# Will this change to a Trainium2 kernel pass its check?

The kernel runs 3 model parts in a row (gte, moonl, ernie) on the 8 cores of one Trainium2 chip. It is written with Tile and Bass and kept as a source tree under src/, which a build step joins into one file. The check builds it, runs it in the instruction-level simulator with the race detector on, and compares the outputs with a reference. The source before the change passes.

## The change

~~~diff
--- a/src/common/exchange.py
+++ b/src/common/exchange.py
@@ -1,10 +1,12 @@
 from src.common.kit import CORES
 GROUPS = [list(range(CORES))]
-def exchange(kit, moves, lane="a"):
+def exchange(kit, moves, lane="a", behind=None):
     with kit.tc.collective(replica_groups=GROUPS, shared_outs=[m[1] for m in moves], sems=len(moves), stream=lane) as cc:
         incs = []
         for (kind, out, src, pattern, sizes), sem in zip(moves, cc.sems):
             incs.append(cc.remote_dma_broadcast_einops(out, src, remote_sem=sem, sizes=sizes, **{kind: pattern}))
+            if behind:
+                kit.late.append((cc.triggers[-1], behind))
         for (_, out, _, _, _), sem, inc in zip(moves, cc.sems, incs):
             cc.wait_inc(sem, inc, acquire=[out])
 def gather(out, src):
--- a/src/common/kit.py
+++ b/src/common/kit.py
@@ -10,7 +10,7 @@
 class Kit:
     def __init__(self, tc, ins, outs, arena):
         self.tc, self.nc, self.ins, self.outs, self.arena = tc, tc.nc, ins, outs, arena
-        self.turns = {}
+        self.turns, self.late = {}, []
         self.marks = {}
     def turn(self, name):
         self.turns[name] = self.turns.get(name, -1) + 1
--- a/src/gte/finish.py
+++ b/src/gte/finish.py
@@ -1,7 +1,6 @@
 from src.common.exchange import exchange, gather
 from src.common.ffn import add_shares
 from src.common.kit import Alu
-from src.common.order import wait_for
 from src.common.transpose import columns_to_rows
 from src.gte.config import SPAN, SPANS
 from src.gte.output import norm
@@ -13,9 +12,8 @@
         norm(kit, y, None, x, s, "gte_g_m", "gte_b_m")
 def send(kit):
     rows = kit.sb("gte_y_tok")
-    (copy,) = columns_to_rows(kit, rows[:], kit.sb("gte_y")[:], 3)
-    wait_for(kit, copy, kit.marks["moonl_queries"])
+    columns_to_rows(kit, rows[:], kit.sb("gte_y")[:], 3)
     every = kit.sb("gte_y_all")
-    exchange(kit, [gather(every[:], rows[:])], "out")
+    exchange(kit, [gather(every[:], rows[:])], "out", behind="moonl_queries")
     kit.nc.sync.dma_start(out=kit.outs[0][:, :].rearrange("(i r) d -> i r d", r=8), in_=every[:])
 
--- a/src/gte/load.py
+++ b/src/gte/load.py
@@ -37,21 +37,23 @@
         ps = kit.ps(6 + c, [P, 8, TOKENS], BF16)
         for s in range(8):
             nc.tensor.transpose(ps[:, s, :], rep[:, c, s, :], kit.mats["ident"][:TOKENS, :TOKENS])
-        copy(out[:, c, :], ps[:].rearrange("p s i -> p (s i)"))
-    nc.scalar.copy(kit.sb("gte_cs_own")[:], out[:, :, bass.ds(kit.half_act * QUERIES, QUERIES)])
+        copy(out[:, c, :].rearrange("p (i s) -> p i s", s=8), ps[:].rearrange("p s i -> p i s"))
+        nc.scalar.copy(kit.sb("gte_cs_own")[:, c, :].rearrange("p (s i) -> p s i", s=4), ps[:, bass.ds(kit.half_act * 4, 4), :])
 def bias_columns(kit):
     ps = kit.ps(7, [P, 4], BF16)
     kit.nc.tensor.transpose(ps[:], kit.sb("gte_bias_rows")[:], kit.mats["ident"][:4, :4])
     kit.nc.vector.tensor_copy(kit.sb("gte_bias")[:], ps[:])
 def columns(kit, tile):
-    nc, rows = kit.nc, kit.sb(f"gte_rows{tile}")
+    nc, rows, cols = kit.nc, kit.sb(f"gte_rows{tile}"), kit.sb("gte_cols")
     ps = kit.ps(tile % 2, [P, TILES, P], BF16)
     for k in range(TILES):
         nc.tensor.transpose(ps[:, k, :], rows[:].rearrange("t (p k) -> t k p", k=TILES)[:, k, :], kit.mats["ident"])
-    copy = nc.scalar.copy if tile % 2 else nc.vector.tensor_copy
-    out = kit.sb("gte_cols")[:].rearrange("p k (s i) -> p k s i", s=8)
-    for k in range(0, TILES, 3):
-        copy(out[:, k : k + 3, :, 16 * tile : 16 * tile + 16], ps[:, k : k + 3, :].rearrange("p k (i s) -> p k s i", s=8))
+    for k, copy in ((0, nc.vector.tensor_copy), (3, nc.scalar.copy)):
+        copy(cols[:, k : k + 3, tile * P : (tile + 1) * P], ps[:, k : k + 3, :])
+def half_columns(kit, tile):
+    src = kit.sb("gte_cols")[:, :, tile * P : (tile + 1) * P].rearrange("p k (i s) -> p k s i", s=8)
+    out = kit.sb("gte_cols_own")[:].rearrange("p k (s i) -> p k s i", s=4)[:, :, :, 16 * tile : 16 * tile + 16]
+    kit.nc.scalar.copy(out, src[:, :, bass.ds(kit.half_act * 4, 4), :])
 def own_columns(kit):
     nc, bias, w, x = kit.nc, kit.sb("gte_bias_v"), (kit.sb("gte_w_o"), kit.sb("gte_w_o_rest")), kit.sb("gte_x")
     ps = kit.ps(3, [P, 2, GROUPS], BF16)
--- a/src/gte/plan.py
+++ b/src/gte/plan.py
@@ -1,5 +1,5 @@
 from src.common.kit import BF16, F32, P
-from src.common.stages import G_ATT, G_END, G_FFN, G_OUT, G_QKV, LOAD, M_ATT, M_OUT
+from src.common.stages import G_ATT, G_END, G_FFN, G_OUT, G_QKV, LOAD, M_OUT, M_QKV
 from src.gte.config import ALL, COLS, GROUPS, HEADS, KEY_TILES, QUERIES, SPAN, SPANS, TILES, TOKENS, WIDTH
 def bufs(buf):
     weights = [buf(f"gte_w_{w}", (P, TILES, COLS), BF16, LOAD, G_ATT) for w in ("k", "q", "v")]
@@ -17,7 +17,7 @@
         ]
     return weights + spans + [
         *(buf(f"gte_rows{tile}", (P, WIDTH), BF16, LOAD, G_QKV) for tile in range(KEY_TILES)),
-        buf("gte_cols", (P, TILES, ALL), BF16, LOAD, G_ATT),
+        buf("gte_cols", (P, TILES, ALL), BF16, LOAD, G_QKV),
         buf("gte_x_tok", (TOKENS, WIDTH), BF16, LOAD, G_ATT),
         buf("gte_x", (P, TILES, TOKENS), BF16, G_ATT, G_OUT),
         buf("gte_cs_tok", (TOKENS, 2, 8, 32), BF16, LOAD, G_QKV),
@@ -30,8 +30,9 @@
         buf("gte_bias_v", (P, 2, GROUPS), BF16, G_ATT, G_ATT),
         buf("gte_x_plus", (P, TILES, TOKENS), F32, G_ATT, G_OUT),
         buf("gte_half", (P, 2), F32, LOAD, G_ATT),
-        buf("gte_raw0", (P, 1, QUERIES), BF16, G_QKV, G_QKV),
-        buf("gte_raw1", (P, 1, QUERIES), BF16, G_QKV, G_QKV),
+        *(buf(f"gte_raw_k{i}", (P, 2, P), BF16, G_QKV, G_QKV) for i in range(2)),
+        *(buf(f"gte_raw_q{i}", (P, 1, QUERIES), BF16, G_QKV, G_QKV) for i in range(2)),
+        buf("gte_cols_own", (P, TILES, QUERIES), BF16, G_QKV, G_QKV),
         buf("gte_k", (P, 2, ALL), BF16, G_QKV, G_ATT),
         buf("gte_v", (P, KEY_TILES, COLS), BF16, G_QKV, G_ATT),
         buf("gte_q", (P, HEADS, QUERIES), BF16, LOAD, G_ATT),
@@ -50,7 +51,7 @@
         buf("gte_x1", (P, TILES, TOKENS), F32, G_OUT, G_END),
         buf("gte_sum2", (P, TILES, TOKENS), F32, G_FFN, G_END),
         buf("gte_y", (P, TILES, TOKENS), BF16, G_END, M_OUT),
-        buf("gte_y_tok", (TOKENS, WIDTH), BF16, M_ATT, M_OUT),
-        buf("gte_y_all", (TOKENS, 8, WIDTH), BF16, M_ATT, M_OUT),
+        buf("gte_y_tok", (TOKENS, WIDTH), BF16, M_QKV, M_OUT),
+        buf("gte_y_all", (TOKENS, 8, WIDTH), BF16, M_QKV, M_OUT),
     ]
 
--- a/src/gte/qkv.py
+++ b/src/gte/qkv.py
@@ -1,43 +1,49 @@
-import concourse.bass as bass
 from concourse.mybir import EngineType
 from src.common.kit import Act, P
 from src.common.rope import turn
 from src.gte.config import COLS, HEADS, KEY_TILES, QUERIES, TILES, place
-from src.gte.load import angles, bias_columns, columns
-PIECES = (("k", 0, 0), ("k", 1, 0), ("k", 0, 1), ("k", 1, 1), ("q", 0, 0), ("q", 1, 0))
-def _project(kit, n):
-    (which, tile, half), nc, cols = PIECES[n], kit.nc, kit.sb("gte_cols")
-    w, ps, column = kit.sb(f"gte_w_{which}"), kit.ps(2 + n % 2, [P, 1, QUERIES]), 2 * (which == "k") + tile
-    own = bass.ds(kit.half_pe * QUERIES, QUERIES) if which == "q" else slice(half * QUERIES, (half + 1) * QUERIES)
+from src.gte.load import angles, bias_columns, columns, half_columns
+def _keys(kit, n):
+    nc, cols, w, raw = kit.nc, kit.sb("gte_cols"), kit.sb("gte_w_k"), kit.sb(f"gte_raw_k{n % 2}")
+    ps = kit.ps(2 + n % 2, [P, 2, P])
+    for tile in range(2):
+        for k in range(TILES):
+            nc.tensor.matmul(ps[:, tile, :], lhsT=w[:, k, 64 * tile : 64 * tile + P], rhs=cols[:, k, n * P : (n + 1) * P], start=k == 0, stop=k == TILES - 1)
+        nc.scalar.activation(raw[:, tile, :], ps[:, tile, :], Act.Identity, bias=kit.sb("gte_bias")[:, 2 + tile : 3 + tile])
+def _turn_keys(kit, n):
+    at = slice(n * P, (n + 1) * P)
+    turn(kit, kit.sb(f"gte_raw_k{n % 2}")[:], kit.mats["gte_swap"], kit.sb("gte_cs")[:, :, at], 4 + n % 2, (f"turn_one{n % 2}", f"turn_two{n % 2}"),
+         [(slice(0, P), kit.sb("gte_k")[:, :, at])])
+def _values(kit, n):
+    nc, cols, w = kit.nc, kit.sb("gte_cols"), kit.sb("gte_w_v")
+    ps = kit.ps(6 + n % 2, [P, COLS])
     for k in range(TILES):
-        nc.tensor.matmul(ps[:, 0, :], lhsT=w[:, k, 64 * tile : 64 * tile + P], rhs=cols[:, k, own], start=k == 0, stop=k == TILES - 1)
-    nc.scalar.activation(kit.sb(f"gte_raw{n % 2}")[:], ps[:], Act.Identity, bias=kit.sb("gte_bias")[:, column : column + 1])
-def _turn(kit, n):
-    which, tile, half = PIECES[n]
-    if which == "k":
-        writes = [(slice(0, P), kit.sb("gte_k")[:, tile : tile + 1, half * QUERIES : (half + 1) * QUERIES])]
-        cs = kit.sb("gte_cs")[:, :, half * QUERIES : (half + 1) * QUERIES]
-    else:
-        writes = [(place(h)[1], kit.sb("gte_q")[place(h)[1], h : h + 1, :]) for h in range(HEADS) if place(h)[0] == tile]
-        cs = kit.sb("gte_cs_own")
-    turn(kit, kit.sb(f"gte_raw{n % 2}")[:], kit.mats["gte_swap"], cs, 4 + n % 2, (f"turn_one{n % 2}", f"turn_two{n % 2}"), writes)
-def _values(kit, tile):
-    nc, cols, w = kit.nc, kit.sb("gte_cols"), kit.sb("gte_w_v")
-    ps = kit.ps(tile % 2, [P, COLS])
+        nc.tensor.matmul(ps[:], lhsT=cols[:, k, n * P : (n + 1) * P], rhs=w[:, k, :], start=k == 0, stop=k == TILES - 1)
+    nc.vector.tensor_copy(kit.sb("gte_v")[:, n, :], ps[:])
+def _queries(kit, tile):
+    nc, cols, w = kit.nc, kit.sb("gte_cols_own"), kit.sb("gte_w_q")
+    ps = kit.ps(2 + (KEY_TILES + tile) % 2, [P, 1, QUERIES])
     for k in range(TILES):
-        nc.tensor.matmul(ps[:], lhsT=cols[:, k, tile * P : (tile + 1) * P], rhs=w[:, k, :], start=k == 0, stop=k == TILES - 1)
-    nc.scalar.copy(kit.sb("gte_v")[:, tile, :], ps[:])
+        nc.tensor.matmul(ps[:, 0, :], lhsT=w[:, k, 64 * tile : 64 * tile + P], rhs=cols[:, k, :], start=k == 0, stop=k == TILES - 1)
+    nc.scalar.activation(kit.sb(f"gte_raw_q{tile}")[:], ps[:], Act.Identity, bias=kit.sb("gte_bias")[:, tile : tile + 1])
+def _turn_queries(kit, tile):
+    writes = [(place(h)[1], kit.sb("gte_q")[place(h)[1], h : h + 1, :]) for h in range(HEADS) if place(h)[0] == tile]
+    n = (KEY_TILES + tile) % 2
+    turn(kit, kit.sb(f"gte_raw_q{tile}")[:], kit.mats["gte_swap"], kit.sb("gte_cs_own"), 4 + n, (f"turn_one{n}", f"turn_two{n}"), writes)
 def qkv(kit):
     with kit.tc.manual_schedule(engines={EngineType.PE, EngineType.Activation, EngineType.DVE}):
         angles(kit)
-        for tile in range(KEY_TILES):
-            columns(kit, tile)
         bias_columns(kit)
-        _project(kit, 0)
-        for n in range(len(PIECES)):
-            if n + 1 < len(PIECES):
-                _project(kit, n + 1)
-            _turn(kit, n)
-            if n < KEY_TILES:
-                _values(kit, n)
+        for n in range(KEY_TILES):
+            columns(kit, n)
+            if n:
+                _turn_keys(kit, n - 1)
+            _keys(kit, n)
+            half_columns(kit, n)
+            _values(kit, n)
+        _queries(kit, 0)
+        _turn_keys(kit, KEY_TILES - 1)
+        _queries(kit, 1)
+        for tile in range(2):
+            _turn_queries(kit, tile)
 
--- a/src/schedule.py
+++ b/src/schedule.py
@@ -1,6 +1,7 @@
 from src.common.arena import Arena, Buf
 from src.common.consts import const_bufs, consts, set_consts, warm
 from src.common.kit import BF16, Kit
+from src.common.order import wait_for
 from src.common.scratch import scratch_bufs
 from src.common.stages import E_END
 from src.common.stream import Stream, weight
@@ -37,11 +38,11 @@
     kit = Kit(tc, ins, outs, Arena(tc, stack, bufs))
     kit.vec, kit.tables, kit.stream = vec, Tables(kit), Stream(kit)
     stage = Stages(kit)
-    kit.half_pe, kit.half_act = tc.nc.tensor.partition_id() // 4, tc.nc.scalar.partition_id() // 4
+    kit.half_act = tc.nc.scalar.partition_id() // 4
     kit.me = tc.nc.gpsimd.partition_id()
     kit.half = kit.me // 4
     (ident, swaps), (tiles, angles) = consts(kit), gte_load.tokens(kit)
-    stage.stream(None, ident, angles, tiles, gte_load.projection(kit, "k"), gte_load.biases(kit), swaps, gte_load.projection(kit, "q"), gte_load.projection(kit, "v"))
+    stage.stream(None, ident, angles, tiles[:1], gte_load.projection(kit, "k"), gte_load.biases(kit), tiles[1:2], gte_load.projection(kit, "v"), swaps, tiles[2:], gte_load.projection(kit, "q"))
     kit.me_sync = tc.nc.sync.partition_id()
     stage.fence()
     kit.tables.switch(EXP_LN)
@@ -67,12 +68,12 @@
     stage("moonl latents", moonl_qkv.normed, moonl_qkv.latents)
     stage.fence()
     stage("ernie keys", ernie_cache.transposes(2, 4), warm_up(6))
+    stage("gte send", gte_finish.send)
     stage.fence()
     stage("moonl heads", moonl_qkv.heads)
     stage.fence()
     stage("moonl attention", moonl_attention.attention)
     stage.fence()
-    stage("gte send", gte_finish.send)
     stage.stream("moonl_queries", *weights("ernie", "q"))
     stage("warm", warm_up(6))
     stage("moonl output", moonl_output.output)
@@ -93,6 +94,8 @@
     stage("ernie ffn", ernie_ffn.ffn, warm_up(6))
     stage.fence()
     stage("ernie finish", ernie_finish.finish)
+    for inst, mark in kit.late:
+        wait_for(kit, inst, kit.marks[mark])
 def weights(layer, *names):
     return [f"{layer}_w_{n}" for n in names]
 def warm_up(count):
~~~

## Review

The diff moves the gte send stage before the moonl heads and adds a late loop that calls wait_for after the last stage in src/schedule.py, before the function weights. How are the stages around the send ordered, and where does the function that holds the loop end?

~~~text
$ cat -n src/schedule.py | sed -n '28,107p'
28	from src.moonl import output as moonl_output
29	from src.moonl import plan as moonl_plan
30	from src.moonl import qkv as moonl_qkv
31	VECTORS = (("gte_g_a", 768), ("gte_b_a", 768), ("gte_g_m", 768), ("gte_b_m", 768), ("moonl_g_a", 1024), ("moonl_g_c", 256),
32	           ("moonl_g_m", 1024), ("ernie_g_a", 1024), ("ernie_g_m", 1024))
33	def run(tc, ins, outs, stack):
34	    vec = Vectors(VECTORS)
35	    bufs = const_bufs(Buf, E_END) + scratch_bufs(Buf) + vec.bufs(Buf, E_END)
36	    bufs += gte_plan.bufs(Buf) + moonl_plan.bufs(Buf) + ernie_plan.bufs(Buf)
37	    kit = Kit(tc, ins, outs, Arena(tc, stack, bufs))
38	    kit.vec, kit.tables, kit.stream = vec, Tables(kit), Stream(kit)
39	    stage = Stages(kit)
40	    kit.half_pe, kit.half_act = tc.nc.tensor.partition_id() // 4, tc.nc.scalar.partition_id() // 4
41	    kit.me = tc.nc.gpsimd.partition_id()
42	    kit.half = kit.me // 4
43	    (ident, swaps), (tiles, angles) = consts(kit), gte_load.tokens(kit)
44	    stage.stream(None, ident, angles, tiles, gte_load.projection(kit, "k"), gte_load.biases(kit), swaps, gte_load.projection(kit, "q"), gte_load.projection(kit, "v"))
45	    kit.me_sync = tc.nc.sync.partition_id()
46	    stage.fence()
47	    kit.tables.switch(EXP_LN)
48	    stage("gte prepare", set_consts, warm_up(8))
49	    stage.fence()
50	    stage("gte small", gte_load.clear, gte_load.load_own, moonl_load.clear, vec.load, moonl_load.load, ernie_load.load)
51	    stage.stream(None, gte_load.output_weight(kit), *weights("gte", "gate", "up", "down"), *weights("moonl", "kv", "lift", "q", "o", "gate", "up", "down"))
52	    stage("gte qkv", gte_qkv.qkv)
53	    stage("gte attention", gte_attention.attention)
54	    stage.fence()
55	    stage("prepare", turn_vectors, gte_load.own_columns)
56	    stage.fence()
57	    stage("gte output", gte_output.output)
58	    stage("prepare", moonl_load.turn_weight, moonl_load.prepare, ernie_load.prepare, warm_up(8))
59	    stage.fence()
60	    stage("gte ffn", gte_ffn.ffn)
61	    stage.stream("gte_ffn", "ernie_keys", *weights("ernie", "k", "v"))
62	    stage.fence()
63	    stage("ernie keys", ernie_cache.transposes(0, 2))
64	    stage.fence()
65	    stage("gte finish", gte_finish.finish)
66	    stage.stream("gte_finish1", "ernie_vals")
67	    stage("moonl latents", moonl_qkv.normed, moonl_qkv.latents)
68	    stage.fence()
69	    stage("ernie keys", ernie_cache.transposes(2, 4), warm_up(6))
70	    stage.fence()
71	    stage("moonl heads", moonl_qkv.heads)
72	    stage.fence()
73	    stage("moonl attention", moonl_attention.attention)
74	    stage.fence()
75	    stage("gte send", gte_finish.send)
76	    stage.stream("moonl_queries", *weights("ernie", "q"))
77	    stage("warm", warm_up(6))
78	    stage("moonl output", moonl_output.output)
79	    stage("ernie keys", ernie_cache.transposes(4, 6), warm_up(4))
80	    stage.fence()
81	    stage("moonl ffn", moonl_ffn.ffn)
82	    stage.stream("moonl_ffn", ernie_load.output_weight(kit, 0), ernie_load.output_weight(kit, 1))
83	    stage.fence()
84	    stage("moonl finish", moonl_finish.first)
85	    stage.stream("moonl_finish0", *weights("ernie", "gate", "up", "down"))
86	    stage("ernie qkv", ernie_qkv.normed, ernie_qkv.queries_and_keys, ernie_qkv.values)
87	    stage.fence()
88	    stage("ernie attention", ernie_attention.attention)
89	    stage("ernie output", ernie_output.output)
90	    stage.fence()
91	    stage("moonl send", moonl_finish.second, moonl_finish.send)
92	    stage.fence()
93	    stage("ernie ffn", ernie_ffn.ffn, warm_up(6))
94	    stage.fence()
95	    stage("ernie finish", ernie_finish.finish)
96	def weights(layer, *names):
97	    return [f"{layer}_w_{n}" for n in names]
98	def warm_up(count):
99	    return lambda kit: warm(kit, count, 7)
100	def turn_vectors(kit):
101	    kit.vec.turn(kit, 3)
102	class Stages:
103	    def __init__(self, kit):
104	        self.kit = kit
105	    def __call__(self, name, *parts):
106	        with self.kit.nc.named_scope(name.replace(" ", "_")):
107	            for part in parts:
~~~

The send now follows the ernie key transposes of line 69 and precedes the fence of line 70; the function ends at line 95, and the fence body lies below line 107. The diff passes a cc.triggers entry to wait_for after all stages. Where are wait_for, marks, fences and half_pe defined and used in src?

~~~text
$ grep -rnE 'wait_for|marks|priority|half_pe|triggers|def fence|def stream|add_dep|lane=|exchange\(|manual_schedule' src
src/gte/output.py:14:                kit.marks.setdefault("gte_output", mm)
src/gte/output.py:20:        exchange(kit, [gather(kit.sb(f"gte_x1_all{s}")[:], half[:])], "ab"[s])
src/gte/finish.py:4:from src.common.order import wait_for
src/gte/finish.py:17:    wait_for(kit, copy, kit.marks["moonl_queries"])
src/gte/finish.py:19:    exchange(kit, [gather(every[:], rows[:])], "out")
src/gte/attention.py:39:    with kit.tc.manual_schedule(engines={EngineType.PE}):
src/gte/attention.py:54:    exchange(kit, [scatter(kit.sb("gte_mix_recv")[:], kit.sb("gte_mix")[:])], "a")
src/gte/attention.py:56:    exchange(kit, [scatter(kit.sb("gte_mix_rest_recv")[:], kit.sb("gte_mix_rest")[:])], "b")
src/gte/ffn.py:14:        exchange(kit, [scatter(kit.sb(f"gte_recv{s}")[:], part[:])], "ab"[s])
src/gte/qkv.py:11:    own = bass.ds(kit.half_pe * QUERIES, QUERIES) if which == "q" else slice(half * QUERIES, (half + 1) * QUERIES)
src/gte/qkv.py:31:    with kit.tc.manual_schedule(engines={EngineType.PE, EngineType.Activation, EngineType.DVE}):
src/ernie/output.py:12:    exchange(kit, [gather(kit.sb("ernie_x1_all")[:], x1[:])])
src/ernie/ffn.py:25:    exchange(kit, [gather(kit.sb("ernie_recv")[:], part[:])])
src/moonl/output.py:20:        exchange(kit, [gather(kit.sb(f"moonl_h2_all{s}")[:], h2[:])], "ab"[s])
src/moonl/finish.py:17:    exchange(kit, [gather(every[:], rows[:])], "out")
src/moonl/attention.py:30:    with kit.tc.manual_schedule(engines={EngineType.PE}):
src/moonl/attention.py:42:    exchange(kit, [scatter(kit.sb("moonl_mix_recv")[:], out[:])])
src/moonl/ffn.py:14:        exchange(kit, [scatter(kit.sb(f"moonl_recv{s}")[:], part[:])], "ab"[s])
src/moonl/qkv.py:17:        exchange(kit, [gather(kit.sb(f"moonl_h_all{half}")[:], h[:, 4 * half : 4 * half + 4, :].rearrange("p t n -> p (t n)"))], lane)
src/moonl/qkv.py:33:    exchange(kit, [gather(kit.sb("moonl_lat_all")[:], lat[:]), gather(kit.sb("moonl_k_rot_all")[ROPED], k_rot)])
src/moonl/qkv.py:42:            kit.marks.setdefault("moonl_queries", mm)
src/moonl/qkv.py:72:    with kit.tc.manual_schedule(engines={EngineType.PE}):
src/schedule.py:40:    kit.half_pe, kit.half_act = tc.nc.tensor.partition_id() // 4, tc.nc.scalar.partition_id() // 4
src/schedule.py:109:    def fence(self):
src/schedule.py:111:    def stream(self, gate, *loads, queue=None):
src/schedule.py:116:            return self.kit.stream.window(f"stream_{gate}", flat, self.kit.marks.get(gate), queue)
src/common/kit.py:14:        self.marks = {}
src/common/stream.py:2:from src.common.order import wait_for
src/common/stream.py:20:            wait_for(self.kit, section, gate)
src/common/order.py:8:def wait_for(kit, later, earlier):
src/common/ffn.py:12:                kit.marks.setdefault(f"{cfg.name}_ffn", mm)
src/common/ffn.py:28:        kit.marks.setdefault(name, mm)
src/common/exchange.py:3:def exchange(kit, moves, lane="a"):
~~~

The grep placed wait_for at src/common/order.py:8, the mark moonl_queries at src/moonl/qkv.py:42, and half_pe in lines that the diff removes. Hazards to work: a trigger gated on a later PE instruction may block its queue; gte_cols order and layout. What does wait_for do to the two instructions?

~~~text
$ cat -n src/common/order.py | sed -n '1,20p'
1	from concourse import mybir
2	_DATA = mybir.DependencyReason.DATA
3	SYNC = mybir.DependencyInfo(mybir.DependencyClass.Sync, _DATA)
4	NO_SYNC = mybir.DependencyInfo(mybir.DependencyClass.NoSync, _DATA)
5	def _inst(x):
6	    inner = getattr(x, "ins", None)
7	    return inner if hasattr(inner, "name") else x
8	def wait_for(kit, later, earlier):
9	    kit.tc.add_manual_dep(_inst(later), _inst(earlier).name, SYNC)
10	def issue_behind(kit, later, earlier):
11	    kit.tc.add_manual_dep(_inst(later), _inst(earlier).name, NO_SYNC)
~~~

The same grep placed the mark at src/moonl/qkv.py:42, exchanges at 17 and 33, and a PE manual schedule at 72. Which exchanges and PE instructions come before the marked matmul, on which lanes, and which inputs does that matmul wait on?

~~~text
$ cat -n src/moonl/qkv.py | sed -n '8,87p'
8	def normed(kit):
9	    x, h, rstd = kit.sb("gte_y"), kit.sb("moonl_h"), kit.sb("rstd0")[:, :TOKENS]
10	    squares = kit.sb("square0")[:, : OF_GTE * TOKENS].rearrange("p (t n) -> p t n", n=TOKENS)
11	    own = x[:, :, FIRST:]
12	    kit.nc.vector.tensor_tensor(out=squares, in0=own, in1=own, op=Alu.mult)
13	    inverse_rms(kit, rstd, squares, [source(t) for t in range(TILES)], WIDTH, EPS, 0)
14	    gain = kit.vec.col("moonl_g_a")
15	    scale(kit, h[:], own, gain, rstd, "ffn_act0")
16	    for half, lane in enumerate("bc"):
17	        exchange(kit, [gather(kit.sb(f"moonl_h_all{half}")[:], h[:, 4 * half : 4 * half + 4, :].rearrange("p t n -> p (t n)"))], lane)
18	def latents(kit):
19	    nc, w, h, lat, raw = kit.nc, kit.sb("moonl_w_kv"), kit.sb("moonl_h"), kit.sb("moonl_lat"), kit.sb("moonl_raw_k")
20	    ps, rot = kit.ps(1, [P, 2, TOKENS]), kit.ps(2, [P, 1, TOKENS])
21	    project(kit, ps, TILES, lambda k, m: w[:, k, m * P : (m + 1) * P], lambda k: h[:, k, :])
22	    for k in range(TILES):
23	        nc.tensor.matmul(rot[ROPED, 0, :], lhsT=w[:, k, LATENT:], rhs=h[:, k, :], start=k == 0, stop=k == TILES - 1)
24	    squares = kit.sb("half0")[:, : 2 * TOKENS].rearrange("p (t n) -> p t n", n=TOKENS)
25	    nc.scalar.activation(squares, ps[:], Act.Square)
26	    rstd = kit.sb("mean")[:, :TOKENS]
27	    inverse_rms(kit, rstd, squares, range(2), LATENT, EPS, 0)
28	    gain = kit.vec.col("moonl_g_c")
29	    scale(kit, lat[:].rearrange("p (t n) -> p t n", n=TOKENS), ps[:], gain, rstd, "ffn_act1")
30	    nc.scalar.copy(raw[ROPED], rot[ROPED])
31	    k_rot = kit.sb("moonl_k_rot")[ROPED]
32	    turn(kit, raw[ROPED], kit.mats["moonl_swap"], kit.sb("moonl_cs"), 3, ("turn_one0", "turn_two0"), [(ROPED, k_rot.unsqueeze(1))], ROPED)
33	    exchange(kit, [gather(kit.sb("moonl_lat_all")[:], lat[:]), gather(kit.sb("moonl_k_rot_all")[ROPED], k_rot)])
34	def queries(kit):
35	    nc, w, every, q, raw = kit.nc, kit.sb("moonl_w_q_turned"), [kit.sb(f"moonl_h_all{i}") for i in range(2)], kit.sb("moonl_q"), kit.sb("moonl_raw_q")
36	    banks = [kit.ps(4 + part, [P, ALL]) for part in range(2)]
37	    for part, (low, high) in enumerate(((0, P), (P, OWN * DIMS))):
38	        for k in range(TILES):
39	            h = every[k // 4][:, :, k % 4 * TOKENS : (k % 4 + 1) * TOKENS].rearrange("p r (j i) -> p j r i", j=BLOCKS)
40	            out = banks[part][: high - low, :].rearrange("p (j r i) -> p j r i", j=BLOCKS, r=8)
41	            mm = nc.tensor.matmul(out, lhsT=w[:, k, low:high], rhs=h, start=k == 0, stop=k == TILES - 1)
42	            kit.marks.setdefault("moonl_queries", mm)
43	        if part == 0:
44	            nc.scalar.copy(raw[NOPE:], banks[0][NOPE:].unsqueeze(1))
45	            lift_keys(kit)
46	            rows = slice(NOPE, P)
47	            writes = [(slice(NOPE + ROPE * n, NOPE + ROPE * (n + 1)), q[ROPED, n : n + 1, :]) for n in range(OWN)]
48	            turn(kit, raw[rows], kit.mats["moonl_swap"], kit.sb("moonl_cs_all"), 6, ("turn_one0", "turn_two0"), writes, rows)
49	    for part in range(2):
50	        nc.scalar.copy(q[:NOPE, part, :], banks[part][:NOPE])
51	def lift_keys(kit):
52	    nc, w, lat, keys = kit.nc, kit.sb("moonl_w_lift"), kit.sb("moonl_lat_tiles"), kit.sb("moonl_k")
53	    every, rot = kit.sb("moonl_lat_all"), kit.sb("moonl_k_rot_all")
54	    for k in range(2):
55	        src = by_block(every[:, :, k * TOKENS : (k + 1) * TOKENS])
56	        nc.vector.tensor_copy(lat[:, k].rearrange("p j (r i) -> p j r i", r=8), src)
57	    for h in range(OWN):
58	        ps = kit.ps(h, [NOPE, ALL])
59	        for k in range(2):
60	            nc.tensor.matmul(ps[:], lhsT=w[:, k, h * P : h * P + NOPE], rhs=lat[:, k].rearrange("p j n -> p (j n)"), start=k == 0, stop=k == 1)
61	        nc.vector.tensor_copy(keys[:NOPE, h, :], ps[:])
62	        nc.gpsimd.tensor_copy(blocks(keys[ROPED, h, :]), by_block(rot[ROPED]))
63	def lift_values(kit):
64	    nc, w, lat = kit.nc, kit.sb("moonl_w_lift"), kit.sb("moonl_lat_tiles")
65	    ps = kit.ps(2, [P, BLOCKS, OWN, 64])
66	    for j in range(BLOCKS):
67	        for k in range(2):
68	            cols = w[:, k, :].rearrange("p (h c) -> p h c", h=OWN)[:, :, NOPE:]
69	            nc.tensor.matmul(ps[:, j], lhsT=lat[:, k, j, :], rhs=cols, start=j == 0 and k == 0, stop=k == 1, skip_group_check=True)
70	    nc.scalar.copy(kit.sb("moonl_v")[:], ps[:].rearrange("p j h c -> p j (h c)"))
71	def heads(kit):
72	    with kit.tc.manual_schedule(engines={EngineType.PE}):
73	        queries(kit)
74	        lift_values(kit)
75	def by_block(view):
76	    return view.rearrange("p r (j i) -> p j r i", j=BLOCKS)
77	def blocks(tile):
78	    return tile.rearrange("p (j r i) -> p j r i", j=BLOCKS, r=8)
~~~

order.py:9 adds a Sync dependency on the named earlier instruction; qkv.py:42 marks the first queries matmul, run in the heads stage after the fence of schedule.py:70, whereas the trigger is made before that fence. New hazard: a cycle through the fence. Does the fence body order the trigger before the matmul?

~~~text
$ cat -n src/schedule.py | sed -n '102,125p'
102	class Stages:
103	    def __init__(self, kit):
104	        self.kit = kit
105	    def __call__(self, name, *parts):
106	        with self.kit.nc.named_scope(name.replace(" ", "_")):
107	            for part in parts:
108	                part(self.kit)
109	    def fence(self):
110	        self.kit.tc.no_sync_barrier()
111	    def stream(self, gate, *loads, queue=None):
112	        flat = []
113	        for load in loads:
114	            flat += load_of(self.kit, load) if isinstance(load, str) else load
115	        with self.kit.nc.named_scope(f"stream_{gate}"):
116	            return self.kit.stream.window(f"stream_{gate}", flat, self.kit.marks.get(gate), queue)
117	def load_of(kit, name):
118	    if name in ("ernie_keys", "ernie_vals"):
119	        return ernie_load.cache(kit, name, name.replace("keys", "k_past").replace("vals", "v_past"))
120	    return weight(kit, name)
~~~

The trigger passed to wait_for comes from cc.triggers in exchange, whose meaning no src line explains. Where does the library define the triggers list, the manual dependency call and the fences used by the scheduler?

~~~text
$ grep -rnE 'triggers|def add_manual_dep|def tile_set_cur_priority|no_sync_barrier|def .*fence|def .*barrier|def collective|priority_fence' lib/concourse
(library or docs, not printed)
~~~

Each stage.fence is a no_sync_barrier (schedule.py:110). The library grep pointed to tile_rust.pyi:824 for that barrier and did not show a triggers attribute, which stays open. On the stub text above line 824, does the barrier order instructions of all engines in both directions?

~~~text
$ cat -n lib/concourse/tile_rust.pyi | sed -n '802,848p'
(library or docs, not printed)
~~~

The same grep pointed to tile_rust.pyi:675 for add_manual_dep and 695 to 705 for the collective slots and fences. May add_manual_dep name an instruction that was made later in program order?

~~~text
$ cat -n lib/concourse/tile_rust.pyi | sed -n '650,725p'
(library or docs, not printed)
~~~

A dependency of the trigger on a matmul traced behind the fence would likely oppose the fence. What do docs say about cycles and about collective triggers?

~~~text
$ grep -rnE 'triggers|no_sync_barrier|cycle of|dependency cycle|[Cc]yclic|add_manual_dep' docs
(library or docs, not printed)
~~~

The library lines did not show how a collective exposes its triggers. Which stub lines declare the collective context, its sems, wait_inc and remote broadcast members, and does one of them say where the trigger stands?

~~~text
$ grep -rnE 'trigger|wait_inc|class .*Collective|remote_dma_broadcast_einops' lib/concourse/tile_rust.pyi
(library or docs, not printed)
~~~

The stub grep hit only tile_rust.pyi:1046, so the collective members stay unseen; the docs grep pointed to 02-tile.md:276 on dependency lines. Where in lib is the collective context with its trigger order described?

~~~text
$ grep -rnE 'TileCollectiveC|\.triggers|self\.triggers|triggers:|def remote_dma_broadcast_einops|trigger_dma|def wait_inc' lib/concourse
(library or docs, not printed)
~~~

The grep pointed to lib/concourse/tile.py:713 for the triggers list, with appends at 1007 and 1104 and the broadcast method at 952. Is the entry appended at 1007 an ordinary traced instruction that stands where the exchange is called, hence before the fence after the send?

~~~text
$ cat -n lib/concourse/tile.py | sed -n '952,1022p'
(library or docs, not printed)
~~~

Yes: tile.py:989-1007 creates the trigger on nc.gpsimd at the call and stores it. PSUM banks, arena bytes and the reordered gte columns stay open. Does the build refuse the forward wait against the fence?

## Verdict

1. The change calls the gte send after the transposes of schedule.py:69, before the fence of line 70, and replaces the copy's wait by a wait of the send's trigger, added once all stages are traced.
2. Before, the send stood at line 75, after the heads of line 71, so its copy waited for a matmul that was traced earlier.
3. Now tile.py:989-1007 creates the trigger on nc.gpsimd at the call, before the fence. The mark is the first queries matmul (moonl/qkv.py:41-42), set within heads, hence after the fence. order.py:9 makes the trigger wait for it with a Sync dependency.
4. The fence is no_sync_barrier (schedule.py:110). By the stub at tile_rust.pyi:821-824, whatever the engine, code traced earlier in the same basic block stays in front of code traced later, without waits; the call has no effect in a tile_critical body, and once a strict barrier follows, a loop, branch or block() after it loses this order unless no_sync_barrier is called once more. The orders are thus trigger, fence, matmul, and by the dependency matmul, trigger. This is a cycle in what the scheduler must order; no read line exempts a gpsimd trigger. It weighs most, and likely makes the build refuse the kernel.
5. Without the fence, the marked matmul would not need the late trigger: it reads moonl_h_all0 (qkv.py:39-41), sent on lane b before (16-17).
6. Open, as their files were not read: live bytes of gte_y_tok and gte_y_all from M_QKV, the PSUM banks, the new i,s column order against attention and values, and the half offset of gte_cols_own. They weigh less than the cycle.

Forecast: deadlock.

## The check

~~~text
tile_stack_gte_moonl_ernie.py: 43 modules, 1380 lines
E   concourse.bass_interp.DeadlockException: Deadlock detected!
1 failed
~~~

## Finding the cause

The build or the run ended in a deadlock exception, as forecast, but the printed lines do not show its parties. Which instruction, engine or semaphore does check.log name as waiting, and does it name a barrier?

~~~text
$ grep -rnE '[Dd]eadlock|[Ww]aiting|stuck|barrier|RemoteDMA|moonl_queries|src/' check.log
2:Core 0, ins I-1388, InstRemoteDMABroadcastHostgenTriggerAnt from src/common/exchange.py:7 deadlocked waiting for instruction I-1398, InstMatmult from src/moonl/qkv.py:41 to complete in instruction I-1388
3:Core 0, ins I-1389, InstRemoteWaitInc from src/common/exchange.py:11 deadlocked waiting for instruction I-1388, InstRemoteDMABroadcastHostgenTriggerAnt from src/common/exchange.py:7 to complete in instruction I-1389
4:Core 0, ins I-1390, InstDMACopy from src/gte/finish.py:18 deadlocked waiting for instruction I-1389, InstRemoteWaitInc from src/common/exchange.py:11 to complete in instruction I-1390
5:Core 0, ins I-1391, InstTileBarrier from src/schedule.py:113 deadlocked waiting for instruction I-1388, InstRemoteDMABroadcastHostgenTriggerAnt from src/common/exchange.py:7 to start in instruction I-1391
6:Core 0, ins I-1391, InstTileBarrier from src/schedule.py:113 deadlocked waiting for instruction I-1389, InstRemoteWaitInc from src/common/exchange.py:11 to start in instruction I-1391
7:Core 0, ins I-1391, InstTileBarrier from src/schedule.py:113 deadlocked waiting for instruction I-1390, InstDMACopy from src/gte/finish.py:18 to start in instruction I-1391
8:Core 0, ins I-1394, InstTileManualSchedule from src/moonl/qkv.py:72 deadlocked waiting for instruction I-1391, InstTileBarrier from src/schedule.py:113 to start in instruction I-1394
9:Core 0, ins I-1398, InstMatmult from src/moonl/qkv.py:41 deadlocked waiting for instruction I-1391, InstTileBarrier from src/schedule.py:113 to start in instruction I-1398
10:Core 0, ins I-1399, InstMatmult from src/moonl/qkv.py:41 deadlocked waiting for instruction I-1398, InstMatmult from src/moonl/qkv.py:41 to start in instruction I-1399
11:Core 0, ins I-1399, InstMatmult from src/moonl/qkv.py:41 deadlocked waiting for instruction I-1391, InstTileBarrier from src/schedule.py:113 to start in instruction I-1399
12:Core 0, ins I-1400, InstMatmult from src/moonl/qkv.py:41 deadlocked waiting for instruction I-1399, InstMatmult from src/moonl/qkv.py:41 to start in instruction I-1400
13:Core 0, ins I-1400, InstMatmult from src/moonl/qkv.py:41 deadlocked waiting for instruction I-1391, InstTileBarrier from src/schedule.py:113 to start in instruction I-1400
14:Core 0, ins I-1401, InstMatmult from src/moonl/qkv.py:41 deadlocked waiting for instruction I-1400, InstMatmult from src/moonl/qkv.py:41 to start in instruction I-1401
15:Core 0, ins I-1401, InstMatmult from src/moonl/qkv.py:41 deadlocked waiting for instruction I-1391, InstTileBarrier from src/schedule.py:113 to start in instruction I-1401
16:Core 0, ins I-1402, InstMatmult from src/moonl/qkv.py:41 deadlocked waiting for instruction I-1401, InstMatmult from src/moonl/qkv.py:41 to start in instruction I-1402
17:Core 0, ins I-1402, InstMatmult from src/moonl/qkv.py:41 deadlocked waiting for instruction I-1391, InstTileBarrier from src/schedule.py:113 to start in instruction I-1402
[cut]
~~~

check.log:2-9 names the cycle: trigger I-1388, barrier I-1391, matmul I-1398. The scheduler at the build stopped. Moving the send below one fence changes where its tiles are first opened; in src/common/arena.py, does tile placement depend on the place of that call?

~~~text
$ cat -n src/common/arena.py | sed -n '1,70p'
1	import math
2	from typing import NamedTuple
3	from concourse import mybir
4	SBUF_BYTES = 206 * 1024
5	BANK_BYTES = 2048
6	ALIGN = 32
7	class Buf(NamedTuple):
8	    name: str
9	    shape: tuple
10	    dtype: object
11	    born: int
12	    last: int
13	    @property
14	    def bytes(self):
15	        size = math.prod(self.shape[1:]) * mybir.dt.size(self.dtype)
16	        return -(-size // ALIGN) * ALIGN
17	def place(bufs, limit=SBUF_BYTES):
18	    out, done = {}, []
19	    for b in sorted(bufs, key=lambda b: -b.bytes * (b.last - b.born + 1)):
20	        taken = sorted((out[o.name], out[o.name] + o.bytes) for o in done if o.born <= b.last and b.born <= o.last)
21	        at = 0
22	        for low, high in taken:
23	            if at + b.bytes <= low:
24	                break
25	            at = max(at, high)
26	        assert at + b.bytes <= limit, f"no room for {b.name}: {at} + {b.bytes} bytes"
27	        assert b.name not in out, b.name
28	        out[b.name] = at
29	        done.append(b)
30	    return out
31	class Arena:
32	    def __init__(self, tc, stack, bufs):
33	        self.bufs = {b.name: b for b in bufs}
34	        self.offsets = place(bufs)
35	        self.pool = stack.enter_context(tc.sbuf_pool(name="arena", bufs=1))
36	        self.banks = stack.enter_context(tc.psum_pool(name="banks", bufs=1))
37	        self.tiles = {}
38	        self.count = 0
39	    def sb(self, name):
40	        if name not in self.tiles:
41	            b = self.bufs[name]
42	            self.tiles[name] = self.pool.tile(list(b.shape), b.dtype, name=name, offset=self.offsets[name])
43	        return self.tiles[name]
44	    def ps(self, bank, shape, dtype, banks=1):
45	        self.count += 1
46	        size = math.prod(shape[1:]) * mybir.dt.size(dtype)
47	        assert size <= banks * BANK_BYTES and bank + banks <= 8, (bank, shape)
48	        return self.banks.tile(list(shape), dtype, name=f"ps{self.count}", offset=bank * BANK_BYTES)
~~~

Which lines now surround the send stage and the late loop in src/schedule.py?

~~~text
$ cat -n src/schedule.py | sed -n '64,100p'
64	    stage("ernie keys", ernie_cache.transposes(0, 2))
65	    stage.fence()
66	    stage("gte finish", gte_finish.finish)
67	    stage.stream("gte_finish1", "ernie_vals")
68	    stage("moonl latents", moonl_qkv.normed, moonl_qkv.latents)
69	    stage.fence()
70	    stage("ernie keys", ernie_cache.transposes(2, 4), warm_up(6))
71	    stage("gte send", gte_finish.send)
72	    stage.fence()
73	    stage("moonl heads", moonl_qkv.heads)
74	    stage.fence()
75	    stage("moonl attention", moonl_attention.attention)
76	    stage.fence()
77	    stage.stream("moonl_queries", *weights("ernie", "q"))
78	    stage("warm", warm_up(6))
79	    stage("moonl output", moonl_output.output)
80	    stage("ernie keys", ernie_cache.transposes(4, 6), warm_up(4))
81	    stage.fence()
82	    stage("moonl ffn", moonl_ffn.ffn)
83	    stage.stream("moonl_ffn", ernie_load.output_weight(kit, 0), ernie_load.output_weight(kit, 1))
84	    stage.fence()
85	    stage("moonl finish", moonl_finish.first)
86	    stage.stream("moonl_finish0", *weights("ernie", "gate", "up", "down"))
87	    stage("ernie qkv", ernie_qkv.normed, ernie_qkv.queries_and_keys, ernie_qkv.values)
88	    stage.fence()
89	    stage("ernie attention", ernie_attention.attention)
90	    stage("ernie output", ernie_output.output)
91	    stage.fence()
92	    stage("moonl send", moonl_finish.second, moonl_finish.send)
93	    stage.fence()
94	    stage("ernie ffn", ernie_ffn.ffn, warm_up(6))
95	    stage.fence()
96	    stage("ernie finish", ernie_finish.finish)
97	    for inst, mark in kit.late:
98	        wait_for(kit, inst, kit.marks[mark])
99	def weights(layer, *names):
100	    return [f"{layer}_w_{n}" for n in names]
~~~

In src/common/arena.py, offsets come from plan stages and each tile is allocated at its first sb call; how the pool releases a tile was not shown. The send at line 71 stands before the fence of line 72. Does placing it between that fence and the heads remove the cycle?

check.log:2-9 shows a stop of Tile's scheduler at the build. Trigger I-1388 (src/common/exchange.py:7) waits for matmul I-1398 (src/moonl/qkv.py:41) to complete. Barrier I-1391 (src/schedule.py:113) waits for the trigger, the arrival wait I-1389 and the DMA copy I-1390 to start. The matmul waits for the barrier to start. The cycle is trigger, matmul, barrier, trigger. The change set it off: the send at schedule.py:71 is traced before the fence of line 72, and the loop at lines 97-98 makes its trigger wait for the mark of the heads stage, traced after that fence at line 73. Here the forward wait failed with a fence between its two ends.

~~~diff
--- a/src/schedule.py
+++ b/src/schedule.py
@@ -68,8 +68,8 @@
     stage("moonl latents", moonl_qkv.normed, moonl_qkv.latents)
     stage.fence()
     stage("ernie keys", ernie_cache.transposes(2, 4), warm_up(6))
+    stage.fence()
     stage("gte send", gte_finish.send)
-    stage.fence()
     stage("moonl heads", moonl_qkv.heads)
     stage.fence()
     stage("moonl attention", moonl_attention.attention)
~~~

The trigger and the marked matmul then lie between the same two fences, so the scheduler can start the matmul, then the trigger, then the next barrier. The build likely completes, and the check likely passes, with the unread column layout as the remaining doubt.

~~~text
tile_stack_gte_moonl_ernie.py: 43 modules, 1380 lines
E   concourse.bass_interp.DeadlockException: Deadlock detected!
E   Tile moonl_lat_tiles_1407 (needed by I-1408, InstTensorCopy from src/moonl/qkv.py:56) is waiting for a slot of tag 'offset=159744 bytes=2048 bufs=1 align_bytes=32' of pool 'arena' (bufs=1); all of that tag's slots are held by moonl_cs_all_921.
E   If the tiles on a line above must be live at the same time, raise bufs= for their tag or give some of them another tag.
E   If tiles on the same bytes must be live at the same time, give one of them other bytes, for example with offset= or a larger ring window.
Core 0 deadlocked waiting for tile slot moonl_lat_tiles_1407 (space=SB, bytes=262144, tag=Some("offset=159744 bytes=2048 bufs=1 align_bytes=32_arena_95")) in I-1408
Core 0 deadlocked waiting for tile slot moonl_lat_tiles_1407 (space=SB, bytes=262144, tag=Some("offset=159744 bytes=2048 bufs=1 align_bytes=32_arena_95")) in I-1409
(cores stuck: [0]; every core's waits and its program are in check.log)
1 failed
~~~

The build still deadlocks; the printed lines name moonl_lat_tiles waiting for bytes held by moonl_cs_all, and no longer a barrier. Which waits in check.log name the trigger or the tile slots now?

~~~text
$ grep -rnE 'exchange.py.*deadlocked|deadlocked waiting for (tile|slot|queue|release)|finish.py.*deadlocked|release|holds|held by|I-1(38|39|40)[0-9].*deadlocked' check.log
607:Core 0, ins I-1571, InstRemoteDMABroadcastHostgenTriggerAnt from src/common/exchange.py:4 deadlocked waiting for instruction I-1448, InstTileBarrier from src/schedule.py:113 to start in instruction I-1571
608:Core 0, ins I-1572, InstRegisterAlu from src/common/exchange.py:4 deadlocked waiting for instruction I-1448, InstTileBarrier from src/schedule.py:113 to start in instruction I-1572
609:Core 0, ins I-1573, InstRemoteDMABroadcastHostgenTriggerAnt from src/common/exchange.py:7 deadlocked waiting for instruction I-1571, InstRemoteDMABroadcastHostgenTriggerAnt from src/common/exchange.py:4 to complete in instruction I-1573
610:Core 0, ins I-1573, InstRemoteDMABroadcastHostgenTriggerAnt from src/common/exchange.py:7 deadlocked waiting for instruction I-1569, InstTensorTensor from src/moonl/attention.py:41 to complete in instruction I-1573
611:Core 0, ins I-1573, InstRemoteDMABroadcastHostgenTriggerAnt from src/common/exchange.py:7 deadlocked waiting for instruction I-1448, InstTileBarrier from src/schedule.py:113 to start in instruction I-1573
612:Core 0, ins I-1573, InstRemoteDMABroadcastHostgenTriggerAnt from src/common/exchange.py:7 deadlocked waiting for instruction I-1572, InstRegisterAlu from src/common/exchange.py:4 to start in instruction I-1573
613:Core 0, ins I-1574, InstRemoteWaitInc from src/common/exchange.py:11 deadlocked waiting for instruction I-1573, InstRemoteDMABroadcastHostgenTriggerAnt from src/common/exchange.py:7 to complete in instruction I-1574
614:Core 0, ins I-1574, InstRemoteWaitInc from src/common/exchange.py:11 deadlocked waiting for instruction I-1571, InstRemoteDMABroadcastHostgenTriggerAnt from src/common/exchange.py:4 to start in instruction I-1574
615:Core 0, ins I-1574, InstRemoteWaitInc from src/common/exchange.py:11 deadlocked waiting for instruction I-1448, InstTileBarrier from src/schedule.py:113 to start in instruction I-1574
1510:Core 0, ins I-1675, InstRemoteDMABroadcastHostgenTriggerAnt from src/common/exchange.py:4 deadlocked waiting for instruction I-1575, InstTileBarrier from src/schedule.py:113 to start in instruction I-1675
1511:Core 0, ins I-1675, InstRemoteDMABroadcastHostgenTriggerAnt from src/common/exchange.py:4 deadlocked waiting for instruction I-1574, InstRemoteWaitInc from src/common/exchange.py:11 to start in instruction I-1675
1512:Core 0, ins I-1676, InstRegisterAlu from src/common/exchange.py:4 deadlocked waiting for instruction I-1573, InstRemoteDMABroadcastHostgenTriggerAnt from src/common/exchange.py:7 to start in instruction I-1676
1513:Core 0, ins I-1676, InstRegisterAlu from src/common/exchange.py:4 deadlocked waiting for instruction I-1575, InstTileBarrier from src/schedule.py:113 to start in instruction I-1676
1514:Core 0, ins I-1676, InstRegisterAlu from src/common/exchange.py:4 deadlocked waiting for instruction I-1572, InstRegisterAlu from src/common/exchange.py:4 to start in instruction I-1676
[cut]
~~~

The new message gives offset 159744 and 2048 bytes for moonl_lat_tiles. In src, which plan stages are moonl_lat_tiles, moonl_cs_all and the send's tiles given, and where is each used?

~~~text
$ grep -rnE 'moonl_lat_tiles|moonl_cs_all|gte_y_tok|gte_y_all|^[A-Z_, ]+ = range|M_QKV|M_LAT' src
src/gte/plan.py:2:from src.common.stages import G_ATT, G_END, G_FFN, G_OUT, G_QKV, LOAD, M_OUT, M_QKV
src/gte/plan.py:54:        buf("gte_y_tok", (TOKENS, WIDTH), BF16, M_QKV, M_OUT),
src/gte/plan.py:55:        buf("gte_y_all", (TOKENS, 8, WIDTH), BF16, M_QKV, M_OUT),
src/gte/finish.py:14:    rows = kit.sb("gte_y_tok")
src/gte/finish.py:16:    every = kit.sb("gte_y_all")
src/ernie/plan.py:2:from src.common.stages import E_ATT, E_END, E_FFN, E_OUT, E_QKV, G_ATT, G_END, G_FFN, LOAD, M_END, M_FFN, M_OUT, M_QKV
src/ernie/plan.py:9:        buf("ernie_w_q", (P, TILES, 2048), BF16, M_QKV, E_QKV),
src/moonl/plan.py:2:from src.common.stages import E_END, E_OUT, G_ATT, G_END, G_FFN, G_OUT, LOAD, M_ATT, M_END, M_FFN, M_OUT, M_QKV
src/moonl/plan.py:15:        buf("moonl_w_kv", (P, TILES, 288), BF16, LOAD, M_QKV),
src/moonl/plan.py:17:        buf("moonl_w_q_turned", (P, TILES, OWN * DIMS), BF16, G_OUT, M_QKV),
src/moonl/plan.py:18:        buf("moonl_w_lift", (P, 2, 256), BF16, LOAD, M_QKV),
src/moonl/plan.py:25:        buf("moonl_cs", (P, 2, TOKENS), BF16, LOAD, M_QKV),
src/moonl/plan.py:28:        buf("moonl_cs_all", (P, 2, ALL), BF16, LOAD, M_QKV),
src/moonl/plan.py:30:        buf("moonl_h", (P, TILES, TOKENS), BF16, M_QKV, M_QKV),
src/moonl/plan.py:31:        buf("moonl_lat", (P, 2 * TOKENS), BF16, M_QKV, M_QKV),
src/moonl/plan.py:32:        buf("moonl_raw_k", (P, 1, TOKENS), BF16, M_QKV, M_QKV),
src/moonl/plan.py:33:        buf("moonl_k_rot", (P, TOKENS), BF16, M_QKV, M_QKV),
src/moonl/plan.py:34:        buf("moonl_raw_q", (P, 1, ALL), BF16, M_QKV, M_QKV),
src/moonl/plan.py:37:        *(buf(f"moonl_h_all{half}", (P, 8, TILES // 2 * TOKENS), BF16, G_END, M_QKV) for half in range(2)),
src/moonl/plan.py:38:        buf("moonl_lat_tiles", (P, 2, BLOCKS, P), BF16, M_ATT, M_ATT),
src/moonl/plan.py:47:        buf("moonl_mix_recv", (P, 8, TOKENS), BF16, M_QKV, M_OUT),
src/moonl/load.py:20:    nc, tok, rep, out = kit.nc, kit.sb("moonl_all_tok"), kit.sb("moonl_all_rep"), kit.sb("moonl_cs_all")
src/moonl/qkv.py:48:            turn(kit, raw[rows], kit.mats["moonl_swap"], kit.sb("moonl_cs_all"), 6, ("turn_one0", "turn_two0"), writes, rows)
src/moonl/qkv.py:52:    nc, w, lat, keys = kit.nc, kit.sb("moonl_w_lift"), kit.sb("moonl_lat_tiles"), kit.sb("moonl_k")
src/moonl/qkv.py:64:    nc, w, lat = kit.nc, kit.sb("moonl_w_lift"), kit.sb("moonl_lat_tiles")
src/common/stages.py:1:(LOAD, G_QKV, G_ATT, G_OUT, G_FFN, G_END, M_QKV, M_ATT, M_OUT, M_FFN, M_END, E_QKV, E_ATT, E_OUT, E_FFN, E_END) = range(16)
~~~

src/moonl/plan.py:28 ends moonl_cs_all at M_QKV and line 38 bears moonl_lat_tiles at M_ATT, so they may share bytes, yet qkv.py opens the tiles at line 52 before the read of line 48. Which other tiles of the heads have the same stage split?

~~~text
$ cat -n src/moonl/plan.py | sed -n '8,66p'
8	            buf(f"moonl_h2_{s}", (P, TILES * SPAN), BF16, M_OUT, M_FFN),
9	            buf(f"moonl_h2_all{s}", (P, 8, TILES * SPAN), BF16, M_ATT, M_FFN),
10	            buf(f"moonl_hid{s}", (P, 3, 8 * SPAN), BF16, M_FFN, M_FFN),
11	            buf(f"moonl_part{s}", (P, 8, TILES * SPAN), BF16, M_FFN, M_END),
12	            buf(f"moonl_recv{s}", (P, 8, TILES * SPAN), BF16, M_FFN, E_OUT),
13	        ]
14	    return spans + [
15	        buf("moonl_w_kv", (P, TILES, 288), BF16, LOAD, M_QKV),
16	        buf("moonl_w_q", (P, TILES, OWN * DIMS), BF16, LOAD, G_FFN),
17	        buf("moonl_w_q_turned", (P, TILES, OWN * DIMS), BF16, G_OUT, M_QKV),
18	        buf("moonl_w_lift", (P, 2, 256), BF16, LOAD, M_QKV),
19	        buf("moonl_w_o", (P, TILES, WIDTH), BF16, LOAD, M_OUT),
20	        buf("moonl_w_gate", (P, TILES, 352), BF16, LOAD, M_FFN),
21	        buf("moonl_w_up", (P, TILES, 352), BF16, LOAD, M_FFN),
22	        buf("moonl_w_down", (P, 3, WIDTH), BF16, LOAD, M_FFN),
23	        buf("moonl_cs_tok", (TOKENS, 2, 16), BF16, LOAD, G_ATT),
24	        buf("moonl_cs_rep", (TOKENS, 2, P), BF16, LOAD, G_ATT),
25	        buf("moonl_cs", (P, 2, TOKENS), BF16, LOAD, M_QKV),
26	        buf("moonl_all_tok", (P, 2, BLOCKS, 16), BF16, LOAD, G_ATT),
27	        buf("moonl_all_rep", (P, 2, BLOCKS, P), BF16, LOAD, G_ATT),
28	        buf("moonl_cs_all", (P, 2, ALL), BF16, LOAD, M_QKV),
29	        buf("moonl_masks", (P, 2, P), BF16, LOAD, M_ATT),
30	        buf("moonl_h", (P, TILES, TOKENS), BF16, M_QKV, M_QKV),
31	        buf("moonl_lat", (P, 2 * TOKENS), BF16, M_QKV, M_QKV),
32	        buf("moonl_raw_k", (P, 1, TOKENS), BF16, M_QKV, M_QKV),
33	        buf("moonl_k_rot", (P, TOKENS), BF16, M_QKV, M_QKV),
34	        buf("moonl_raw_q", (P, 1, ALL), BF16, M_QKV, M_QKV),
35	        buf("moonl_lat_all", (P, 8, 2 * TOKENS), BF16, G_END, M_ATT),
36	        buf("moonl_k_rot_all", (P, 8, TOKENS), BF16, G_END, M_ATT),
37	        *(buf(f"moonl_h_all{half}", (P, 8, TILES // 2 * TOKENS), BF16, G_END, M_QKV) for half in range(2)),
38	        buf("moonl_lat_tiles", (P, 2, BLOCKS, P), BF16, M_ATT, M_ATT),
39	        buf("moonl_k", (P, OWN, ALL), BF16, LOAD, M_ATT),
40	        buf("moonl_q", (P, OWN, ALL), BF16, LOAD, M_ATT),
41	        buf("moonl_v", (P, BLOCKS, OWN * 64), BF16, M_ATT, M_ATT),
42	        buf("moonl_max", (P, OWN * BLOCKS), F32, M_ATT, M_ATT),
43	        buf("moonl_diag", (P, OWN * BLOCKS, P), BF16, M_ATT, M_ATT),
44	        buf("moonl_p", (P, OWN, BLOCKS, ALL), BF16, M_ATT, M_ATT),
45	        buf("moonl_inv", (P, ALL), F32, M_ATT, M_ATT),
46	        buf("moonl_mix", (P, 8, TOKENS), BF16, M_ATT, M_OUT),
47	        buf("moonl_mix_recv", (P, 8, TOKENS), BF16, M_QKV, M_OUT),
48	        buf("moonl_x1", (P, TILES, TOKENS), F32, M_OUT, E_OUT),
49	        buf("moonl_y", (P, TILES, TOKENS), BF16, M_END, E_END),
50	        buf("moonl_y_tok", (TOKENS, WIDTH), BF16, E_OUT, E_END),
51	        buf("moonl_y_all", (TOKENS, 8, WIDTH), BF16, E_OUT, E_END),
52	    ]
~~~

Among the heads' tiles, plan.py:38 gives moonl_lat_tiles the stage M_ATT, while qkv.py:41 and 48 still read M_QKV tiles after it is opened; moonl_v is opened at line 70, after its matmuls. Does an earlier birth remove the slot wait?

The message names a second cycle, of a tile slot: moonl_lat_tiles, needed by the copy at src/moonl/qkv.py:56, waits for the bytes at offset 159744 held by moonl_cs_all. Line 45 calls lift_keys, which opens moonl_lat_tiles at line 52, before line 48 reads moonl_cs_all. The new tile thus asks for the slot while moonl_cs_all, still to be read, holds it. The arena may share these bytes because src/moonl/plan.py:28 ends moonl_cs_all at M_QKV and line 38 starts moonl_lat_tiles at M_ATT. Placement in src/common/arena.py:19-29 depends on the whole buffer list, and the diff alters gte buffers in src/gte/plan.py (gte_cols, gte_cols_own, the raw tiles, gte_y_tok, gte_y_all), so it likely brought the two tiles together.

~~~diff
--- a/src/moonl/plan.py
+++ b/src/moonl/plan.py
@@ -35,7 +35,7 @@
         buf("moonl_lat_all", (P, 8, 2 * TOKENS), BF16, G_END, M_ATT),
         buf("moonl_k_rot_all", (P, 8, TOKENS), BF16, G_END, M_ATT),
         *(buf(f"moonl_h_all{half}", (P, 8, TILES // 2 * TOKENS), BF16, G_END, M_QKV) for half in range(2)),
-        buf("moonl_lat_tiles", (P, 2, BLOCKS, P), BF16, M_ATT, M_ATT),
+        buf("moonl_lat_tiles", (P, 2, BLOCKS, P), BF16, M_QKV, M_ATT),
         buf("moonl_k", (P, OWN, ALL), BF16, LOAD, M_ATT),
         buf("moonl_q", (P, OWN, ALL), BF16, LOAD, M_ATT),
         buf("moonl_v", (P, BLOCKS, OWN * 64), BF16, M_ATT, M_ATT),
~~~

The arena then keeps moonl_lat_tiles off every tile whose last stage is M_QKV, so the slot wait on moonl_cs_all should end. The build likely completes and the check likely passes; a new placement of other tiles and the unread column layout are the doubts.

~~~text
tile_stack_gte_moonl_ernie.py: 43 modules, 1380 lines
Relative error of output 0 in the simulator: 3.689e-03
Relative error of output 1 in the simulator: 6.508e-03
Relative error of output 2 in the simulator: 8.012e-03
1 passed
~~~

The fix was run again with one part left out at a time (lines of the changed kernel):
- src/moonl/plan.py:38: needed; without it: E   concourse.bass_interp.DeadlockException: Deadlock detected!
- src/schedule.py:71: not needed, the check passes without it.
- src/schedule.py:72: needed; without it: E   concourse.bass_interp.DeadlockException: Deadlock detected!

What is left of the fix, which passes:

~~~diff
--- a/src/moonl/plan.py
+++ b/src/moonl/plan.py
@@ -35,7 +35,7 @@
         buf("moonl_lat_all", (P, 8, 2 * TOKENS), BF16, G_END, M_ATT),
         buf("moonl_k_rot_all", (P, 8, TOKENS), BF16, G_END, M_ATT),
         *(buf(f"moonl_h_all{half}", (P, 8, TILES // 2 * TOKENS), BF16, G_END, M_QKV) for half in range(2)),
-        buf("moonl_lat_tiles", (P, 2, BLOCKS, P), BF16, M_ATT, M_ATT),
+        buf("moonl_lat_tiles", (P, 2, BLOCKS, P), BF16, M_QKV, M_ATT),
         buf("moonl_k", (P, OWN, ALL), BF16, LOAD, M_ATT),
         buf("moonl_q", (P, OWN, ALL), BF16, LOAD, M_ATT),
         buf("moonl_v", (P, BLOCKS, OWN * 64), BF16, M_ATT, M_ATT),
--- a/src/schedule.py
+++ b/src/schedule.py
@@ -69,7 +69,6 @@
     stage.fence()
     stage("ernie keys", ernie_cache.transposes(2, 4), warm_up(6))
     stage("gte send", gte_finish.send)
-    stage.fence()
     stage("moonl heads", moonl_qkv.heads)
     stage.fence()
     stage("moonl attention", moonl_attention.attention)
~~~

## Why

The change fails in Tile's scheduler at the build. The gte send's trigger (src/common/exchange.py:7), traced before a fence, waits for the first queries matmul (src/moonl/qkv.py:41) to complete; that matmul, traced after the fence, waits for the barrier to start, and the barrier for the trigger. The first fix removed that fence from between them, but its forecast missed a slot wait: moonl_lat_tiles, opened at qkv.py:52, needed bytes held by moonl_cs_all, which line 48 reads later. Bearing moonl_lat_tiles at M_QKV then passed; leaving out either this birth or the fence's removal deadlocked. No run isolates what made the two tiles share bytes. In these runs, the trigger's wait for a later-traced matmul failed across a fence and held without one, while the copy's wait for an earlier-traced matmul held before the change.

Read before the verdict: src/schedule.py:28-107, src/common/order.py:1-20, src/moonl/qkv.py:8-87, src/schedule.py:102-125, lib/concourse/tile_rust.pyi:802-848, lib/concourse/tile_rust.pyi:650-725, lib/concourse/tile.py:952-1022.
